# Will this change to a Trainium2 kernel pass its check?

The kernel runs 3 model parts in a row (whispe, codegen350, persimmon) on the 8 cores of one Trainium2 chip. It is written with Tile and Bass and kept as a source tree under src/, which a build step joins into one file. The check builds it, runs it in the instruction-level simulator with the race detector on, and compares the outputs with a reference. The source before the change passes.

## The change

~~~diff
--- a/src/codegen350/hand_over.py
+++ b/src/codegen350/hand_over.py
@@ -1,8 +1,8 @@
 from src.common.finish import collect, reduce_rows
 from src.common.landing import partial
 from src.common.params import row
-def load(k):
-    row(k, "c.bdn", k.ins["codegen350_b_down"], k.nc.sync)
+def load(k, group):
+    row(k, "c.bdn", k.ins["codegen350_b_down"], group)
 def total(k, rows, tiles, bank):
     k.live[f"c.total{rows.start}"] = ps = k.banks.f32("c_sum", bank, 2)
     reduce_rows(k, ps[rows], [(j, partial(k, "e.got", 1024 * j, 1024)) for j in tiles], rows, "c.bdn", (k["w.y"],))
--- a/src/codegen350/norm_in.py
+++ b/src/codegen350/norm_in.py
@@ -3,9 +3,9 @@
 from src.common.norms import normalize
 from src.common.params import columns
 from src.common.transpose import BLOCKS, turn_rows
-def load(k):
-    columns(k, "c.ga", k.ins["codegen350_g_a"], BLOCKS, k.nc.scalar)
-    columns(k, "c.ba", k.ins["codegen350_b_a"], BLOCKS, k.nc.scalar)
+def load(k, group):
+    columns(k, "c.ga", k.ins["codegen350_g_a"], BLOCKS, group)
+    columns(k, "c.ba", k.ins["codegen350_b_a"], BLOCKS, group)
 def norm(k):
     normalize(k, k.take("c.z"), k["w.total0"], MINE)
 def send(k, bank):
--- a/src/common/params.py
+++ b/src/common/params.py
@@ -3,19 +3,22 @@
     "p.bdn": (0, 0), "w.bo": (32, 0), "w.bdn": (32, 1024), "c.bdn": (64, 0), "w.bv": (64, 1024),
 }
 ROWS_SHAPE = (65, 2048)
-def columns(k, name, source, n, queue=None):
-    _load(k, name, source.rearrange("(p n) -> p n", n=n), [PARTS, n], queue)
+def columns(k, name, source, n, group=None):
+    _load(k, name, source.rearrange("(p n) -> p n", n=n), [PARTS, n], group)
 def tall_columns(k, name, source, n):
     _load(k, name, source.rearrange("(n p) -> p n", p=PARTS), [PARTS, n])
-def _load(k, name, view, shape, queue=None):
-    dtype = BF16 if queue else F32
+def _load(k, name, view, shape, group=None):
+    dtype = F32 if group is None else BF16
     out = k.live[name] = k.small.tile(shape, dtype, name=name.replace(".", "_"), bufs=1)
+    if group is not None:
+        group.append((out, out[:], view))
+        return
     with k.nc.allow_non_contiguous_dma(reason="small vector"):
-        (queue or k.nc.gpsimd).dma_start(out=out[:], in_=view)
-def row(k, name, source, queue):
+        k.nc.gpsimd.dma_start(out=out[:], in_=view)
+def row(k, name, source, group):
     p, at = ROWS[name]
-    n = source.shape[0]
-    queue.dma_start(out=k["k.rows"][p : p + 1, at : at + n], in_=source.rearrange("(o n) -> o n", o=1))
+    to = k["k.rows"][p : p + 1, at : at + source.shape[0]]
+    group.append((k["k.rows"], to, source.rearrange("(o n) -> o n", o=1)))
 def add_row(k, out, name, cols, **flags):
     p, at = ROWS[name]
     one = slice(p, p + 1)
--- a/src/common/stream.py
+++ b/src/common/stream.py
@@ -17,6 +17,12 @@
             self.count += 1
             with k.tc.tile_critical(name=f"load_{one.buffer}", done={(sem, 16): [tile]}):
                 k.nc.sync.dma_start(out=one.view(tile), in_=one.source(k.ins)).then_inc(sem, 16)
+    def small(self, queue, group):
+        k, sem = self.kit, self.kit.tc.alloc_semaphore("small_loads")
+        tiles = list({id(t): t for t, _, _ in group}.values())
+        with k.tc.tile_critical(name="small_loads", done={(sem, 16 * len(group)): tiles}):
+            for _, to, source in group:
+                queue.dma_start(out=to, in_=source).then_inc(sem, 16)
 def blocked(name):
     return lambda ins: ins[name].rearrange("(p k) n -> p k n", k=8)
 def tall(name):
--- a/src/persimmon/finish.py
+++ b/src/persimmon/finish.py
@@ -2,8 +2,8 @@
 from src.common.landing import partial
 from src.common.params import row
 from src.persimmon.config import FIRST, FIRST_COLUMN, ROWS, TILES
-def load(k):
-    row(k, "p.bdn", k.ins["persimmon_b_down"], k.nc.sync)
+def load(k, group):
+    row(k, "p.bdn", k.ins["persimmon_b_down"], group)
 def run(k):
     y, box = k.take("p.y"), k["e.rows2"]
     for half in range(2):
--- a/src/schedule.py
+++ b/src/schedule.py
@@ -36,16 +36,18 @@
     weights = [*w_plan.WEIGHTS, *c_plan.WEIGHTS, *p_plan.WEIGHTS]
     return [*tables, *landing.BUFFERS, *weights, *w_plan.WORK, *c_plan.WORK, *p_plan.WORK]
 def load(k):
+    group = []
     w_norm.load(k)
-    for one in (w_qkv.load, w_out.load, w_hand.load, c_norm.load):
-        one(k)
+    for one in (w_qkv.load, w_out.load, w_hand.load, c_norm.load, c_hand.load, p_finish.load):
+        one(k, group)
+    k.stream.small(k.nc.scalar, group)
     k.nc.scalar.preload_act_table_set(EXP_SET)
     k.stream.run(w_plan.LOADS + c_plan.LOADS)
     for one in (w_up.load, c_up.load, p_up.load):
         one(k)
     w_attend.prepare(k)
     k.local_rows(k.take_rows("w.xl", w.MINE), k.ins["whispe_x"], w.TILES)
-    for one in (c_rotary.load, c_hand.load, p_norm.load, p_finish.load):
+    for one in (c_rotary.load, p_norm.load):
         one(k)
     k.consts.late()
 def run(k):
--- a/src/whispe/hand_over.py
+++ b/src/whispe/hand_over.py
@@ -1,8 +1,8 @@
 from src.common.finish import collect, reduce_rows
 from src.common.landing import partial
 from src.common.params import row
-def load(k):
-    row(k, "w.bdn", k.ins["whispe_b_down"], k.nc.scalar)
+def load(k, group):
+    row(k, "w.bdn", k.ins["whispe_b_down"], group)
 def total(k, rows, tiles, bank):
     k.live[f"w.total{rows.start}"] = ps = k.banks.f32("w_sum", bank, 2)
     parts = [(j, partial(k, "e.got", 1024 * j, 1024)) for j in tiles]
--- a/src/whispe/out_proj.py
+++ b/src/whispe/out_proj.py
@@ -4,10 +4,10 @@
 from src.common.transpose import BLOCKS, turn_rows
 from src.common.types import ALU
 from src.whispe.config import MINE
-def load(k):
-    row(k, "w.bo", k.ins["whispe_b_o"], k.nc.scalar)
-    columns(k, "w.gm", k.ins["whispe_g_m"], BLOCKS, k.nc.scalar)
-    columns(k, "w.bm", k.ins["whispe_b_m"], BLOCKS, k.nc.scalar)
+def load(k, group):
+    row(k, "w.bo", k.ins["whispe_b_o"], group)
+    columns(k, "w.gm", k.ins["whispe_g_m"], BLOCKS, group)
+    columns(k, "w.bm", k.ins["whispe_b_m"], BLOCKS, group)
 def prepare(k):
     k.take("w.z")
     for name in ("w.hi", "w.lo"):
--- a/src/whispe/qkv.py
+++ b/src/whispe/qkv.py
@@ -1,10 +1,10 @@
 from src.common.params import add_row, row, tall_columns
 from src.common.types import ACT, ALU, PARTS
 HALF = 384
-def load(k):
+def load(k, group):
     tall_columns(k, "w.bq", k.ins["whispe_b_q"], 1)
     tall_columns(k, "w.bk", k.ins["whispe_b_k"], 1)
-    row(k, "w.bv", k.ins["whispe_b_v"], k.nc.scalar)
+    row(k, "w.bv", k.ins["whispe_b_v"], group)
 class Projections:
     def __init__(self, k):
         self.k, self.ps = k, {}
~~~

## Review

The diff adds Stream.small in src/common/stream.py, with one semaphore, one critical block and a done count of 16 per grouped load, and it writes k.rows through several entries. This look asks where k.rows is made and filled, who calls columns, row and tile_critical, and where semaphores are allocated in src/.

~~~text
$ grep -rnE 'k\.rows|ROWS_SHAPE|tile_critical|alloc_semaphore|columns\(|[^_a-z]row\(|add_row\(' src
src/main.py:9:from src.common.params import ROWS_SHAPE
src/main.py:20:    Buffer("k.rows", ROWS_SHAPE, BF16, "start", "end"),
src/common/params.py:5:ROWS_SHAPE = (65, 2048)
src/common/params.py:6:def columns(k, name, source, n, queue=None):
src/common/params.py:8:def tall_columns(k, name, source, n):
src/common/params.py:15:def row(k, name, source, queue):
src/common/params.py:18:    queue.dma_start(out=k["k.rows"][p : p + 1, at : at + n], in_=source.rearrange("(o n) -> o n", o=1))
src/common/params.py:19:def add_row(k, out, name, cols, **flags):
src/common/params.py:22:    rhs = k["k.rows"][one, at + cols.start : at + cols.stop]
src/common/stream.py:11:        self.sems = [kit.tc.alloc_semaphore(f"stream{i}") for i in range(RING)]
src/common/stream.py:18:            with k.tc.tile_critical(name=f"load_{one.buffer}", done={(sem, 16): [tile]}):
src/common/consts.py:13:        kit.take("k.rows")
src/common/finish.py:9:        add_row(k, ps[:, n, :], bias, slice(at + wide.start, at + wide.stop), start=True, stop=False)
src/whispe/ffn_up.py:7:    tall_columns(k, "w.bup", k.ins["whispe_b_up"], HIDDEN // 128)
src/whispe/norm_in.py:13:    columns(k, "w.ga", k.ins["whispe_g_a"], BLOCKS)
src/whispe/norm_in.py:14:    columns(k, "w.ba", k.ins["whispe_b_a"], BLOCKS)
src/whispe/hand_over.py:5:    row(k, "w.bdn", k.ins["whispe_b_down"], k.nc.scalar)
src/whispe/out_proj.py:8:    row(k, "w.bo", k.ins["whispe_b_o"], k.nc.scalar)
src/whispe/out_proj.py:9:    columns(k, "w.gm", k.ins["whispe_g_m"], BLOCKS, k.nc.scalar)
src/whispe/out_proj.py:10:    columns(k, "w.bm", k.ins["whispe_b_m"], BLOCKS, k.nc.scalar)
src/whispe/out_proj.py:20:        add_row(k, out, "w.bo", cols, start=True, stop=False)
src/whispe/qkv.py:5:    tall_columns(k, "w.bq", k.ins["whispe_b_q"], 1)
src/whispe/qkv.py:6:    tall_columns(k, "w.bk", k.ins["whispe_b_k"], 1)
src/whispe/qkv.py:7:    row(k, "w.bv", k.ins["whispe_b_v"], k.nc.scalar)
src/whispe/qkv.py:29:        add_row(k, out, "w.bv", slice(0, PARTS), start=True, stop=False)
src/persimmon/ffn_up.py:6:    tall_columns(k, "p.bup", k.ins["persimmon_b_up"], HIDDEN // 128)
src/persimmon/finish.py:6:    row(k, "p.bdn", k.ins["persimmon_b_down"], k.nc.sync)
src/codegen350/ffn_up.py:7:    tall_columns(k, "c.bup", k.ins["codegen350_b_up"], HIDDEN // 128)
src/codegen350/norm_in.py:7:    columns(k, "c.ga", k.ins["codegen350_g_a"], BLOCKS, k.nc.scalar)
src/codegen350/norm_in.py:8:    columns(k, "c.ba", k.ins["codegen350_b_a"], BLOCKS, k.nc.scalar)
src/codegen350/hand_over.py:5:    row(k, "c.bdn", k.ins["codegen350_b_down"], k.nc.sync)
~~~

The grep showed k.rows declared at src/main.py:20, taken at src/common/consts.py:13, written through row and read through add_row at src/common/params.py:22, with a semaphore list at src/common/stream.py:11. This look, from that hit at consts.py:13, asks what else consts does with k.rows before the loads, and what late() does on which engine.

~~~text
$ cat -n src/common/consts.py | sed -n '1,60p'
1	from src.common.types import ALU, AXIS, F32, PARTS, SLICE
2	EPS = 1e-5
3	NEG = -float(2**100)
4	HEAD, TURNED = 64, 32
5	class Consts:
6	    def __init__(self, kit):
7	        nc, self.kit = kit.nc, kit
8	        self.ident = kit.take("k.ident")
9	        nc.gpsimd.memset(self.ident[:], 1.0)
10	        self._where(self.ident, ALU.is_equal, -1, 1, 0.0)
11	        self.ones = kit.take("k.ones")
12	        nc.vector.memset(self.ones[:], 1.0)
13	        kit.take("k.rows")
14	        self.eps = kit.small.tile([PARTS, 1], F32, name="eps", bufs=1)
15	        nc.vector.memset(self.eps[:], EPS)
16	    def _where(self, tile, op, step, per_partition, fill):
17	        self.kit.nc.gpsimd.affine_select(
18	            out=tile[:], in_=tile[:], pattern=[[step, PARTS]], compare_op=op, fill=fill, base=0, channel_multiplier=per_partition
19	        )
20	    def late(self):
21	        nc, k = self.kit.nc, self.kit
22	        for name, sign in (("k.mask_q", 1), ("k.mask_k", -1)):
23	            nc.gpsimd.memset(k.take(name)[:], 0.0)
24	            self._where(k[name], ALU.is_ge, -sign, sign, NEG)
25	        self.swap = k.take("k.swap")
26	        nc.gpsimd.memset(self.swap[:], 0.0)
27	        for base in range(0, PARTS, HEAD):
28	            even, odd = (slice(base + i, base + TURNED + i, 2) for i in range(2))
29	            nc.gpsimd.tensor_scalar(out=self.swap[:, even], in0=self.ident[:, odd], scalar1=-1.0, scalar2=None, op0=ALU.mult)
30	            nc.gpsimd.tensor_copy(out=self.swap[:, odd], in_=self.ident[:, even])
31	    def selectors(self):
32	        nc, k = self.kit.nc, self.kit
33	        self.select = k.take("k.select")
34	        nc.vector.memset(self.select[:], 0.0)
35	        by_row = self.ident[:].rearrange("p (r t) -> p t r", t=SLICE)
36	        for j in range(self.select.shape[1]):
37	            out = self.select[:, j, SLICE * j : SLICE * (j + 1)]
38	            nc.vector.tensor_reduce(out=out, in_=by_row, axis=AXIS.X, op=ALU.max)
~~~

Lines 13 to 15 of src/common/consts.py showed that k.rows is only taken there, with no write; late() writes the masks and swap on gpsimd. This look, from the k.rows hit at src/main.py:20, asks how take places k.rows, which other buffers are declared beside it, and how wide the lifetimes are.

~~~text
$ cat -n src/main.py | sed -n '1,75p'
1	from concourse import mybir
2	from src import schedule
3	from src.common import landing
4	from src.common.arena import Arena, Buffer
5	from src.common.banks import Banks
6	from src.common.consts import Consts
7	from src.common.exchange import Exchange, open_exchange
8	from src.common.kit import Kit
9	from src.common.params import ROWS_SHAPE
10	from src.common.stream import Stream
11	from src.common.types import BF16
12	ORDERED = {mybir.EngineType.PE, mybir.EngineType.Activation, mybir.EngineType.DVE}
13	TABLES = [
14	    Buffer("k.ident", (128, 128), BF16, "start", "end"),
15	    Buffer("k.select", (128, 6, 96), BF16, "start", "end"),
16	    Buffer("k.swap", (128, 128), BF16, "start", "end"),
17	    Buffer("k.mask_q", (128, 128), BF16, "start", "end"),
18	    Buffer("k.mask_k", (128, 128), BF16, "start", "end"),
19	    Buffer("k.ones", (128, 512), BF16, "start", "end"),
20	    Buffer("k.rows", ROWS_SHAPE, BF16, "start", "end"),
21	]
22	def input_shard_spec():
23	    return schedule.shards()
24	def tile_stack_whispe_codegen350_persimmon_kernel(tc, ins, outs):
25	    with tc.sbuf_pool(name="arena", bufs=1) as sbuf, tc.sbuf_pool(name="small", bufs=2) as small, tc.psum_pool(name="banks", bufs=1) as psum:
26	        k = Kit(tc, tc.nc, ins, outs, Arena(sbuf, schedule.buffers(TABLES), schedule.STAGES), Banks(psum), small)
27	        k.stream = Stream(k)
28	        with open_exchange(tc, landing.allocate(k), landing.SENDS) as handle, tc.manual_schedule(engines=ORDERED):
29	            k.exchange = Exchange(k, handle)
30	            k.consts = Consts(k)
31	            schedule.load(k)
32	            schedule.run(k)
~~~

Both sides of the added method lie in src/common/stream.py, named in the diff, where the first grep showed a ring of semaphores at line 11. This look asks how the existing run method orders its semaphore, its critical block and its done count, and what engine it issues on.

~~~text
$ cat -n src/common/stream.py | sed -n '1,50p'
1	from dataclasses import dataclass
2	RING = 12
3	@dataclass(frozen=True)
4	class Load:
5	    buffer: str
6	    view: object
7	    source: object
8	class Stream:
9	    def __init__(self, kit):
10	        self.kit, self.count = kit, 0
11	        self.sems = [kit.tc.alloc_semaphore(f"stream{i}") for i in range(RING)]
12	    def run(self, loads):
13	        k = self.kit
14	        for one in loads:
15	            tile = k.live.get(one.buffer) or k.take(one.buffer)
16	            sem = self.sems[self.count % RING]
17	            self.count += 1
18	            with k.tc.tile_critical(name=f"load_{one.buffer}", done={(sem, 16): [tile]}):
19	                k.nc.sync.dma_start(out=one.view(tile), in_=one.source(k.ins)).then_inc(sem, 16)
20	def blocked(name):
21	    return lambda ins: ins[name].rearrange("(p k) n -> p k n", k=8)
22	def tall(name):
23	    return lambda ins: ins[name].rearrange("(m p) n -> p m n", p=128)
24	def whole(t):
25	    return t[:]
~~~

src/main.py lines 12 and 28 showed manual_schedule over PE, Activation and DVE, and src/common/stream.py lines 2 and 16 to 19 showed run with one DMA of 16 per critical, a ring of 12, issued on sync. Open hazards: the done count of several DMAs on one semaphore, a stall of the Activation order, the non-contiguous check. Where does the library define tile_critical and done?

~~~text
$ grep -rnE 'def tile_critical|done=|done:|_critical|non_contiguous_dma|def manual_schedule|def alloc_semaphore|done_sem' lib/concourse
(library or docs, not printed)
~~~

The library result pointed to tile_critical with its done mapping at lib/concourse/tile_rust.pyi lines 849 to 854, a stub without a body in that hit, and to the guard in bass.py at 1585. Whether several DMAs may share one done entry is open. What do the pages under docs say of done and the engines it holds?

~~~text
$ grep -rnE 'done=|done entry|done map|tile_critical' docs
(library or docs, not printed)
~~~

The earlier library hits named lib/concourse/tile_rust.pyi at 734 for semaphore allocation and 849 to 854 for the critical block, so the contract text should stand around there. This look asks what the stub says about done counts, about tiles listed, and about waits at entry.

~~~text
$ cat -n lib/concourse/tile_rust.pyi | sed -n '845,915p'
(library or docs, not printed)
~~~

The docs grep pointed to docs/trainium-docs/programming-models/02-tile.md, lines 118 to 160, on critical sections; the stub read at 849 to 855 gave only a signature. Values count from entry, and whole tiles are to be listed. What does the page say of entry waits, several DMAs on one semaphore, and partly initialised tiles?

~~~text
$ cat -n docs/trainium-docs/programming-models/02-tile.md | sed -n '114,166p'
(library or docs, not printed)
~~~

Lines 151 to 163 of 02-tile.md say that Tile adds a wait for the listed value to later code whose order hangs on what the body does with a listed tile, holds body instructions for earlier work on their own tensors, and refuses a body that cannot reach its largest value. Partly initialised tiles were not covered. What duties does line 166 onward leave to the kernel?

~~~text
$ cat -n docs/trainium-docs/programming-models/02-tile.md | sed -n '166,200p'
(library or docs, not printed)
~~~

Duties 1 and 2 on lines 168 and 169 ask for true values and an ordered body: small adds 16 per entry and lists 16 times the entry count. Open are whether k.rows is a whole tile through k[...], and whether others share its bytes. From take and k.live in the printed lines: how are they defined, and who reads the grouped columns?

~~~text
$ grep -rnE 'def (take|take_rows|__getitem__|__init__|small|tile|place|release|drop)|return .*live|self\.live|\.tile\(|BLOCKS =|"[cw]\.(ga|ba|gm|bm)"|[a-z]\.release\(|Buffer\("|"[wcp]\.(bdn|bo|bv)"' src/common
src/common/params.py:3:    "p.bdn": (0, 0), "w.bo": (32, 0), "w.bdn": (32, 1024), "c.bdn": (64, 0), "w.bv": (64, 1024),
src/common/params.py:12:    out = k.live[name] = k.small.tile(shape, dtype, name=name.replace(".", "_"), bufs=1)
src/common/transpose.py:1:BLOCKS = 8
src/common/landing.py:4:    Buffer("e.mix", (128, 768), BF16, "start", "end"),
src/common/landing.py:5:    Buffer("e.h0", (128, 4096), BF16, "start", "end"),
src/common/landing.py:6:    Buffer("e.h1", (128, 2048), BF16, "start", "end"),
src/common/landing.py:7:    Buffer("e.got", (128, 6144), BF16, "start", "end"),
src/common/kit.py:15:    def take(self, name):
src/common/kit.py:16:        self.live[name] = self.arena.take(name)
src/common/kit.py:17:        return self.live[name]
src/common/kit.py:18:    def take_rows(self, name, used):
src/common/kit.py:22:    def __getitem__(self, name):
src/common/kit.py:23:        return self.live[name]
src/common/arena.py:36:    def __init__(self, pool, buffers, stages):
src/common/arena.py:40:    def take(self, name):
src/common/arena.py:42:        return self.pool.tile(list(b.shape), b.dtype, offset=self.where[name], name=name.replace(".", "_"))
src/common/banks.py:5:    def __init__(self, pool):
src/common/banks.py:9:        return self.pool.tile([parts, count, WIDE], F32, offset=bank * BANK, name=name)
src/common/banks.py:11:        return self.pool.tile(list(shape), BF16, offset=bank * BANK, name=name)
src/common/stream.py:9:    def __init__(self, kit):
src/common/consts.py:6:    def __init__(self, kit):
src/common/consts.py:14:        self.eps = kit.small.tile([PARTS, 1], F32, name="eps", bufs=1)
src/common/attention.py:6:    def __init__(self, k, tag, tokens, causal, banks):
src/common/attention.py:22:            self.nmax[c] = k.small.tile([PARTS, 2, 2], BF16, name=f"{self.tag}_nmax{c}", bufs=1)
src/common/attention.py:65:        rec = k.small.tile([PARTS, CHUNK], F32, name=f"{self.tag}_rec")
src/common/exchange.py:3:    def __init__(self, kit, handle):
src/common/norms.py:5:    mv = k.small.tile([PARTS, len(xs), 2], F32, name="ln_mv")
src/common/norms.py:11:    stats = k.small.tile([PARTS, n, 6], F32, name="ln_stats")
src/common/norms.py:17:    sums = k.small.tile([PARTS, 3], F32, name="ln_sums")
src/common/norms.py:25:    rstd = k.small.tile([PARTS, mv.shape[1]], F32, name="ln_rstd")
src/common/norms.py:37:    shift = k.small.tile([PARTS, 1], F32, name="ln_shift")
~~~

The guard allow_non_contiguous_dma in src/common/params.py wrapped the columns loads before and small in the diff does not enter it; the earlier library hits named lib/concourse/bass.py at 1585 for its definition. Where is the reason that it sets consulted, and which access pattern does that check refuse?

~~~text
$ grep -rnE '_allow_non_contiguous_dma_reason|non.contiguous|Non-contiguous|not contiguous|last_dim|contiguous_last' lib/concourse/bass.py
(library or docs, not printed)
~~~

The src result showed whole tiles: k[...] returns live[name] at src/common/kit.py 22 to 23, take stores a pool tile, and BLOCKS is 8. The column readers were not shown. The library result pointed to lines 1585 to 1592 of bass.py, which set the reason but show no check. What do the pages in docs say is refused as non-contiguous?

~~~text
$ grep -rnE '[Nn]on.?contiguous|allow_slow' docs
(library or docs, not printed)
~~~

The page 05-dma-engines.md, line 522, says that Bass raises for a strided or non-contiguous last dimension unless the call sits inside allow_non_contiguous_dma. The grouped columns view splits as (p n) with n equal to 8 and keeps n innermost, and row keeps its n innermost, so that rule is met. Readers of the columns and the arena plan were not opened. Does the check on the changed kernel agree with the answer passes?

## Verdict

1. The change gathers five rows and four columns into one critical section on the scalar queue, with one semaphore and a listed value of 16 times the group length, instead of DMAs that Tile tracked itself.
2. Early read: 02-tile.md line 153 has Tile hold later code until the listed value where that code depends on what the body does with the tile. _load and row put the whole tile in each entry, kit.py lines 22 to 23 return the tile that arena.take made, and small lists each tile once. add_row (params.py line 22) reads k.rows, so it should wait for the full count.
3. Count: each of the 9 DMAs adds 16, and 9 times 16 is 144, the listed value. The semaphore is allocated inside small, apart from the stream ring.
4. Overlap: ROWS gives the five rows separate starts; their lengths were not read, and the diff leaves the slots as they were. consts.py line 13 only takes k.rows.
5. Blocked order: Activation keeps written order (main.py lines 12 and 28). The body has no wait of its own, and by 02-tile.md lines 135 and 159 done= removes the entry wait, save for an earlier section that drains, a strict all-engine barrier and earlier loops that keep their semaphores, so a cycle is unlikely.
6. Refusal, the risk that weighs most: small drops the non-contiguous guard. Outside that guard, by 05-dma-engines.md line 522, Bass refuses a strided or non-contiguous last dimension; these views keep a contiguous one. The strided tall_columns loads stay guarded.
7. Open: the readers of the columns and the arena plan were not read; likely harmless, since dtypes and placement stay.

Forecast: passes.

## The check

~~~text
tile_stack_whispe_codegen350_persimmon.py: 40 modules, 1185 lines
Relative error of output 0 in the simulator: 3.464e-03
Relative error of output 1 in the simulator: 4.918e-03
Relative error of output 2 in the simulator: 5.700e-03
1 passed
~~~

## What the pass rests on

The check passed, with relative errors of 3.464e-03, 4.918e-03 and 5.700e-03, which agrees with the answer passes. The order on which safety rests most is likely the listed value 16 * len(group) on the small_loads semaphore. What do the pages say of a wait below the total of several DMAs on one semaphore?

~~~text
$ grep -rnE 'SemaphoreRace|semaphore race|RaceCondition|race detector|16 queues|increments? .* by 16|out of order' docs
(library or docs, not printed)
~~~

The patch lists the value of one DMA, 16, while the body still issues the whole group on one semaphore. Does the build accept the short value, and if so which check reports it?

In src/common/stream.py, small lists 16 * len(group) as the value at which all grouped tiles are finished. That full count makes a later reader wait until each of the 9 DMAs has landed, since they share one semaphore. With 16 listed, the increments of any of the DMAs may meet a reader's wait, while the DMA that writes its own bytes is still in flight. The race detector should likely report a semaphore race, unless the build refuses the short value first.

~~~diff
--- a/src/common/stream.py
+++ b/src/common/stream.py
@@ -20,7 +20,7 @@
     def small(self, queue, group):
         k, sem = self.kit, self.kit.tc.alloc_semaphore("small_loads")
         tiles = list({id(t): t for t, _, _ in group}.values())
-        with k.tc.tile_critical(name="small_loads", done={(sem, 16 * len(group)): tiles}):
+        with k.tc.tile_critical(name="small_loads", done={(sem, 16): tiles}):
             for _, to, source in group:
                 queue.dma_start(out=to, in_=source).then_inc(sem, 16)
 def blocked(name):
~~~

The build likely accepts the value 16, and the run then fails with a SemaphoreRace on small_loads, because different DMAs can meet the wait; a RaceCondition on k_rows or a column tile is the next likeliest outcome.

~~~text
tile_stack_whispe_codegen350_persimmon.py: 40 modules, 1185 lines
E   AssertionError: tile_critical(done=...) (traced at src/common/stream.py:23): the body adds 144 to Sem141 (small_loads), but done= lists 16
1 failed
~~~

## Why

In src/common/stream.py, small issues nine DMAs on the scalar queue; each adds 16 to small_loads, and k.rows and the four column tiles are listed at 144. The changed kernel passed with these values. With 16 listed instead, the build stopped at that section: the body adds 144, but done= lists 16. The refusal shows that the sum is compared; the readers' wait is isolated by no run. The try slipped where the trace has Tile refuse a body that cannot reach its largest value: this one adds more than 16, and was refused. By 02-tile.md line 161, the compile stops where Tile, as far as it is able to count, finds a sum other than the largest listed value. In these runs, listing what the body added held (16 for one DMA in run, 144 for nine in small), and listing 16 against 144 failed.

Read before the verdict: src/common/consts.py:1-60, src/main.py:1-75, src/common/stream.py:1-50, lib/concourse/tile_rust.pyi:845-915, docs/trainium-docs/programming-models/02-tile.md:114-166, docs/trainium-docs/programming-models/02-tile.md:166-200.
